# Will this change to a Trainium2 kernel pass its check?

The kernel runs 3 model parts in a row (starcoder3, gmlpb, pe) on the 8 cores of one Trainium2 chip. It is written with Tile and Bass and kept as a source tree under src/, which a build step joins into one file. The check builds it, runs it in the instruction-level simulator with the race detector on, and compares the outputs with a reference. The source before the change passes.

## The change

~~~diff
--- a/src/gmlp/enter.py
+++ b/src/gmlp/enter.py
@@ -44,7 +44,7 @@
             pe.wait(s.m["ghT"], s.m["win", b, side])
             for k in range(4):
                 for h in (0, 1):
-                    last = pe.e.matmul(ps[64 * h : 64 * h + 64, :256], lhsT=s.ghT[:, k], rhs=s.win[b][:, k, c + 256 * h : c + 256 * h + 256], start=False, stop=k == 3)
+                    last = pe.e.matmul(ps[64 * h : 64 * h + 64, :256], lhsT=s.ghT[:, k], rhs=s.win[b][:, c // 256 + h, k], start=False, stop=k == 3)
             act.wait(pe.mark(last), *s.m.get("uv_free", []))
             for h in (0, 1):
                 g = act.mark(act.e.activation(s.uv[to, 512 * j + 256 * h : 512 * j + 256 * h + 256], ps[64 * h : 64 * h + 64, :256], ACT.Gelu_apprx_tanh))
--- a/src/gmlp/gate.py
+++ b/src/gmlp/gate.py
@@ -58,7 +58,7 @@
     for k in range(12):
         pe.wait(thirds[k // 4])
         for h in (0, 1):
-            last = pe.e.matmul(ps[64 * h : 64 * h + 64, :256], lhsT=s.gpT[:, k], rhs=s.wout[b][:, k, 256 * h : 256 * h + 256], start=False, stop=k == 11)
+            last = pe.e.matmul(ps[64 * h : 64 * h + 64, :256], lhsT=s.gpT[:, k], rhs=s.wout[b][:, h, k], start=False, stop=k == 11)
     done = pe.mark(last)
     dve.wait(done)
     act.wait(done)
--- a/src/gmlp/order.py
+++ b/src/gmlp/order.py
@@ -7,39 +7,37 @@
     x, ready = s.y0[:64, :512], list(s.m["y0", 0])
     for b in (0, 1):
         enter.norm_in(s, b, x, ready)
-        if b == 0:
-            down.send(s, 0, 4, 1)
         fill(s, 11)
         enter.turn(s, b, ring)
         enter.seed(s, b, big)
         fill(s, 2)
         enter.project(s, b, big)
         if b == 0:
-            plan.load_win1(s, 1, (0, 1), [s.m["sv"], (s.pe, s.pe.n)])
-            down.own(s, 0, range(4, 5), s.down_ring, s.act)
+            plan.load_win(s, 1, 1, (0, 1), [s.m["sv"], (s.pe, s.pe.n)])
         else:
             down.settle(s)
-            down.send(s, 1, after=s.m["sv"])
-        fill(s, 8)
+            down.send(s, 0, 4, 1, after=s.m["sv"])
+            eplan.load(s, ("w_k", "w_q"), [s.m["sv"], s.m["wu_over"]])
+        fill(s, 7)
         pos.turn(s, b, ring)
-        fill(s, 8)
+        fill(s, 2)
         gate.mix(s, b, big)
         if b == 0:
-            plan.load_win1(s, 1, (2, 3), [s.m["gate"]])
-            plan.load_win1(s, 0, range(4), ())
+            plan.load_win(s, 1, 1, (2, 3), [s.m["gate"]])
+            plan.load_win(s, 1, 0, range(4), ())
             plan.load_rest1(s)
-            down.send_rows(s, 0, [s.m["gate"]])
+            eplan.load_bias(s)
         else:
-            down.send(s, 2, after=s.m["gate"])
+            down.own(s, 0, range(4, 5), s.down_ring, s.act)
         gate.seed(s, b, big, x, ready)
-        fill(s, 15)
+        fill(s, 12 - 2 * b)
         out = (s.gX, s.y1)[b]
         ready = gate.leave(s, b, s.banks.ring(1, 2, 3), out)
         x = out
-    eplan.load(s, ("w_up",), [s.m["gate"]])
+    eplan.load(s, ("w_v", "w_o"), [s.m["gate"]])
     gate.send(s, ready)
     down.settle(s)
-    eplan.load(s, ("w_down",), [s.m["all1", 0]])
+    eplan.load(s, ("w_up", "w_down"), [s.m["all1", 0]])
     eplan.load_scale(s, s.els, "ls_a", None)
     eplan.load_scale(s, s.elm, "ls_m", None)
     s.m["block1_over"] = [(s.pe, s.pe.n), (s.dve, s.dve.n), (s.act, s.act.n)]
--- a/src/gmlp/plan.py
+++ b/src/gmlp/plan.py
@@ -2,10 +2,13 @@
 from src.common.plan import region
 from src.gmlp.config import N
 def place(s):
-    s.win = [region(s, "F").take(f"win{b}", [128, 4, 3072]) for b in (0, 1)]
-    s.wout = [region(s, "C", 6144).take("wout0", [128, 12, 512]), region(s, "E", 15360).take("wout1", [128, 12, 512])]
+    s.win = [region(s, "F").take(f"win{b}", [128, 12, 4, 256]) for b in (0, 1)]
+    s.wout = [x.take(f"wout{b}", [128, 2, 12, 256]) for b, x in enumerate((region(s, "C", 6144), region(s, "E", 15360)))]
     d = region(s, "D")
     s.wpos_raw = d.take("wpos_raw", [128, 4, 512])
+    s.gs = [d.take(f"gs{b}", [128, 192]) for b in (0, 1)]
+    s.bs = [d.take(f"bs{b}", [128, 192]) for b in (0, 1)]
+    s.rows_a = d.take("rows_a", [128, 1024])
     old = region(s, "G", s.xown_byte)
     s.posT = [old.take(f"posT{b}", [128, 4, 512]) for b in (0, 1)]
     s.gX = d.take("gX", [64, 512])
@@ -13,34 +16,34 @@
     s.uv = d.take("uv", [128, 1536])
     s.sv, s.mixed = d.take("sv", [128, 4, 192]), d.take("mixed", [128, 4, 192])
     s.gate, s.gpT = d.take("gate", [64, 8, 192]), d.take("gpT", [128, 12, 64])
-    s.gs = [d.take(f"gs{b}", [128, 192]) for b in (0, 1)]
-    s.bs = [d.take(f"bs{b}", [128, 192]) for b in (0, 1)]
-    s.rows_a, s.rows_c = d.take("rows_a", [128, 1024]), region(s, "D", 28672).take("rows_c", [128, 1024])
-    s.y1 = region(s, "D", 27648).take("y1", [64, 512])
     s.gsm = d.take("gsm", [128, 48], F32)
+    d.at_ = max(d.at_, d.first + 20 * 1024)
+    s.rows_c, s.y1 = d.take("rows_c", [128, 1024]), d.take("y1", [64, 512])
+    assert d.at_ <= d.first + 24 * 1024
     s.bin_rows, s.bout_rows = [s.rows_a, s.rows_c], [s.rows_a[96:97, :512], s.rows_a[96:97, 512:]]
 def load_first(s, after):
     st, ins = s.stream, s.ins
-    s.m["win", 0, 0] = s.m["win", 0, 1] = st.slices(s.win[0], rows(ins[N + "w_in0"]), 1, after)
-    s.m["wout", 0] = st.slices(s.wout[0], rows(ins[N + "w_out0"]), 6)
+    s.sp.wait(*after)
+    for side in (1, 0):
+        load_win(s, 0, side, range(4), ())
+    for b in (0, 1):
+        s.m["wout", b] = [st.load(s.wout[b][:, h], rows(ins[N + f"w_out{b}"])[:, :, 256 * h : 256 * h + 256]) for h in (0, 1)]
 def _rows(s, out, b):
     return [s.stream.load(out[32 * i : 32 * i + 1, :], b[i * 1024 : (i + 1) * 1024].unsqueeze(0)) for i in range(3)]
-def load_second(s, up_over, quiet):
+def load_second(s, after):
     st, ins = s.stream, s.ins
-    s.sp.wait(*up_over)
+    s.sp.wait(*after)
     s.m["bin", 0] = _rows(s, s.rows_a, ins[N + "b_in0"])
-    s.sp.wait(*quiet)
     s.m["wpos", 0] = st.load(s.wpos_raw, rows(ins[N + "w_pos0"]))
     s.m["bout"] = [st.load(s.bout_rows[b], ins[N + f"b_out{b}"].unsqueeze(0)) for b in (0, 1)]
     s.m["gsbs"] = []
     for b in (0, 1):
         s.m["gsbs"] += [st.load(s.gs[b], ins[N + f"g_s{b}"].partition_broadcast(128)), st.load(s.bs[b], ins[N + f"b_s{b}"].partition_broadcast(128))]
-    s.m["wout", 1] = st.slices(s.wout[1], rows(ins[N + "w_out1"]), 6)
-def load_win1(s, side, ks, after):
+def load_win(s, b, side, ks, after):
     s.sp.wait(*after)
-    w, c = rows(s.ins[N + "w_in1"]), slice(1536 * side, 1536 * side + 1536)
+    w = rows(s.ins[N + f"w_in{b}"]).rearrange("p k (c f) -> p k c f", f=256)
     for k in ks:
-        s.m.setdefault(("win", 1, side), []).append(s.stream.load(s.win[1][:, k : k + 1, c], w[:, k : k + 1, c]))
+        s.m.setdefault(("win", b, side), []).append(s.stream.load(s.win[b][:, 6 * side : 6 * side + 6, k], w[:, k, 6 * side : 6 * side + 6]))
 def load_rest1(s):
     s.m["bin", 1] = _rows(s, s.rows_c, s.ins[N + "b_in1"])
     s.m["wpos", 1] = s.stream.load(s.wpos_raw, rows(s.ins[N + "w_pos1"]), s.m["pos_turned", 0])
--- a/src/gmlp/pos.py
+++ b/src/gmlp/pos.py
@@ -10,7 +10,7 @@
             last = pe.e.transpose(half(ps)[:, r * 128 : (r + 1) * 128], s.wpos_raw[:, p, r * 128 : (r + 1) * 128], s.c["ident"])
         done = pe.mark(last)
         reads.append(done)
-        clock.wait(done, s.m["residual_sent"], s.m["h_read"], s.m["folded", 0])
+        clock.wait(done, s.m["residual_sent"], s.m["h_read"], s.m["folded", 0, 0] if b else None)
         out, src = s.posT[b][:, :, p * 128 : (p + 1) * 128], half(ps)[:, :512].rearrange("p (r q) -> p r q", r=4)
         mark = clock.mark(clock.e.copy(out, src) if clock is s.act else clock.e.tensor_copy(out, src))
         ring.give(i, mark)
--- a/src/pe/mlp.py
+++ b/src/pe/mlp.py
@@ -7,7 +7,7 @@
         b, ps = ring.take(pe)
         pe.wait(s.m["e", "w_up"], s.m["eh2"])
         for k in range(8):
-            last = pe.e.matmul(ps[:, :T], lhsT=s.ew["w_up"][:, k, m * 128 : (m + 1) * 128], rhs=s.eh2[:, k], start=k == 0, stop=k == 7)
+            last = pe.e.matmul(ps[:, :T], lhsT=s.ew["w_up"][:, m, k], rhs=s.eh2[:, k], start=k == 0, stop=k == 7)
         blocks.append((b, ps[:, :T], pe.mark(last)))
     rstd, shift = s.espread[:, 0], s.espread[:, 1]
     dve.wait(*s.m["spread"], s.m["egw"])
@@ -29,7 +29,7 @@
             b, ps = ring.take(pe)
             pe.wait(s.m["e", "w_down"], s.m["ehid"])
             for k in range(4):
-                last = pe.e.matmul(ps, lhsT=s.ehid[:, k, t * 128 : (t + 1) * 128], rhs=s.ew["w_down"][:, k, j * 512 : (j + 1) * 512], start=k == 0, stop=k == 3)
+                last = pe.e.matmul(ps, lhsT=s.ehid[:, k, t * 128 : (t + 1) * 128], rhs=s.ew["w_down"][:, 2 * j : 2 * j + 2, k], start=k == 0, stop=k == 3)
             done = pe.mark(last)
             clock = s.dve if t % 2 else s.act
             clock.wait(done, *s.m["block1_over"])
--- a/src/pe/order.py
+++ b/src/pe/order.py
@@ -5,26 +5,26 @@
 from src.star.order import fill
 def run(s):
     B = s.banks.ring
-    own = lambda j, ring=s.down_ring, clock=s.act: down.own(s, j, range(5), ring, clock)
+    own = lambda j, ring: down.own(s, j, range(5), ring, s.act)
     consts.build_late(s)
     s.preload(ACT.Exp)
     qkv.tables(s, B(1, 2))
     fill(s, 31)
-    own(1)
     enter.own_columns(s, s.pid["pool"])
     plan.store_y1(s)
-    down.send(s, 3, after=s.m["all1", 0])
+    down.settle(s)
+    down.send(s, 1, after=s.m["all1", 0])
+    down.send_rows(s, 0)
+    down.send(s, 2)
     enter.normalise(s, [B(i) for i in (1, 2, 3, 4)])
-    down.send(s, 4)
     fill(s, 5)
     big, small = B(1, 2), B(3, 4)
-    sr, tr, mr = B(0, 7), B(3, 4), B(1)
+    sr, tr, mr = B(0, 2), B(3, 4), B(1)
     k, q = qkv.block(s, "w_k", big), qkv.block(s, "w_q", big)
     qkv.evacuate(s, "w_k", k, big, small)
     v = qkv.block(s, "w_v", big)
     qkv.evacuate(s, "w_q", q, big, small)
     qkv.evacuate(s, "w_v", v, big, small)
-    s.down_ring = B(5, 6, 2)
     for u in range(9):
         if u < 6:
             attend.scores(s, u, sr)
@@ -34,31 +34,40 @@
             attend.finish(s, u - 1)
         if u == 1:
             qkv.turn_v(s, small)
+        if u == 6:
+            down.settle(s)
+            down.send(s, 3)
         if u in (5, 8):
             attend.product(s, (u - 5) // 3, mr)
         if 2 <= u < 8:
             attend.turn(s, u - 2, tr)
     attend.send(s)
     s.preload(ACT.Gelu_apprx_tanh)
-    fill(s, 99)
-    down.settle(s)
-    own_ring, out_ring = B(0, 5), B(1, 2)
+    own_ring, out_ring = B(0, 1), B(2, 3)
+    own(1, own_ring)
     own(2, own_ring)
-    down.send_rows(s, 1, [s.m["emixall"]])
-    down.send(s, 5)
-    own(3, own_ring)
+    fill(s, 4)
     out.weight_sums(s, B(4))
     for t in range(3):
         out.tile(s, t, out_ring)
     out.send_stats(s)
-    out.send_x2(s, B(3))
-    own(4, own_ring)
-    out.statistics(s, [B(6), B(7)])
-    down.send_rows(s, 2, [s.m["eh2"]])
+    out.send_x2(s, B(4))
+    fill(s, 19)
+    out.statistics(s, [B(3), B(4)])
+    fill(s, 6)
+    down.settle(s)
+    down.send_rows(s, 1, [s.m["eh2"]])
+    down.send(s, 4)
+    own(3, own_ring)
+    fill(s, 99)
+    down.settle(s)
+    down.send(s, 5)
     mlp.up(s, B(1, 2, 3, 4))
     out.send_residual(s)
+    own(4, own_ring)
+    down.send_rows(s, 2)
+    mlp.down(s, B(4, 5, 6, 7))
     own(5, own_ring)
     down.send_rows(s, 3)
-    mlp.down(s, B(4, 5, 6, 7))
     mlp.own(s, B(1, 2))
 
--- a/src/pe/out.py
+++ b/src/pe/out.py
@@ -10,7 +10,7 @@
     pe.e.matmul(o, lhsT=s.c["ones"][0:1, :], rhs=s.ebo, start=True, stop=False)
     pe.wait(s.m["emixall"])
     for k in range(8):
-        last = pe.e.matmul(o, lhsT=s.emixall[:, k, t * 128 : (t + 1) * 128], rhs=s.ew["w_o"][:, k], start=False, stop=k == 7)
+        last = pe.e.matmul(o, lhsT=s.emixall[:, k, t * 128 : (t + 1) * 128], rhs=s.ew["w_o"][:, 0, k], start=False, stop=k == 7)
     done = pe.mark(last)
     slot, d = s.ehn.take(dve)
     dve.wait(done, s.m["els_a"], s.m["exown"])
@@ -45,7 +45,7 @@
     pe.wait(ready, s.m["e", "w_up"])
     for m in range(4):
         for k in range(8):
-            last = pe.e.matmul(ps[:, 2 * m : 2 * m + 2], lhsT=s.ew["w_up"][:, k, m * 128 : (m + 1) * 128], rhs=s.egb[:, k], start=k == 0, stop=k == 7)
+            last = pe.e.matmul(ps[:, 2 * m : 2 * m + 2], lhsT=s.ew["w_up"][:, m, k], rhs=s.egb[:, k], start=k == 0, stop=k == 7)
     done = pe.mark(last)
     dve.wait(done)
     dve.wait(dve.mark(dve.e.tensor_copy(s.egw, ps[:, :8].rearrange("p (m v) -> p m v", m=4))))
--- a/src/pe/plan.py
+++ b/src/pe/plan.py
@@ -5,7 +5,7 @@
 from src.pe.config import N, T, D, TILES
 def place(s):
     f, a, c, d = region(s, "F"), region(s, "A"), region(s, "C", 6144), region(s, "D")
-    s.ew = {n: a.take("e" + n, [128, k, m]) for n, k, m in (("w_k", 8, 128), ("w_q", 8, 128), ("w_v", 8, 128), ("w_o", 8, 128), ("w_up", 8, 512), ("w_down", 4, D))}
+    s.ew = {n: a.take("e" + n, sh) for n, sh in (("w_k", [128, 1, 8, 128]), ("w_q", [128, 1, 8, 128]), ("w_v", [128, 1, 8, 128]), ("w_o", [128, 1, 8, 128]), ("w_up", [128, 4, 8, 128]), ("w_down", [128, 4, 4, 256]))}
     s.all1 = c.take("all1", [128, 4, 512])
     s.emixall = c.take("emixall", [128, 8, T])
     s.els = c.take("els", [128, 128])
@@ -31,7 +31,7 @@
     s.elm = region(s, "E", 28672).take("elm", [48, D])
     s.ebo = region(s, "F", 24 * 1024 + 1536).take("ebo", [1, 128])
     s.all2 = [s.nc.dram_tensor(f"all2_{h}", [T, 512], s.y2.dtype) for h in range(2)]
-    s.out1 = s.nc.dram_tensor("out1", [512, 512], s.y2.dtype)
+    s.out1 = s.nc.dram_tensor("out1", [2, 512, 256], s.y2.dtype)
     g = region(s, "G", 2304, 4864)
     s.ecos, s.esin = g.take("ecos", [128, T]), g.take("esin", [128, T])
     s.eraw = [g.take(f"eraw{i}", [128, TILES, 32]) for i in range(2)]
@@ -47,13 +47,18 @@
     st, ins = s.stream, s.ins
     s.m["etab"] = [st.load(r, ins[N + n].rearrange("(p t) w -> p t w", p=128), after) for n, r in zip(("cos", "sin"), s.eraw)]
     s.m["ebo"] = st.load(s.ebo, ins[N + "b_o"].unsqueeze(0))
-    s.m["ebd"] = st.load(s.rows_c[96:97, :], ins[N + "b_down"].unsqueeze(0))
+def load_bias(s):
+    s.m["ebd"] = s.stream.load(s.rows_c[96:97, :], s.ins[N + "b_down"].unsqueeze(0))
 def load(s, names, after):
     s.sp.wait(*after)
     for n in names:
-        s.m["e", n] = s.stream.slices(s.ew[n], rows(s.ins[N + n]), 8)
+        w, src = s.ew[n], rows(s.ins[N + n])
+        f = w.shape[3]
+        s.m["e", n] = [s.stream.load(w[:, c], src[:, :, f * c : f * c + f]) for c in range(w.shape[1])]
 def load_scale(s, out, name, after):
     s.m["e" + name] = s.stream.load(out, s.ins[N + name].partition_broadcast(out.shape[0]), [after])
 def store_y1(s):
-    s.m["out1"] = s.stream.load(s.out1[:, :].rearrange("(i p) f -> p i f", p=128), s.all1, [s.m["all1", 0], s.m["all1", 3]])
+    ready = [s.m["all1", 0], s.m["all1", 3]]
+    for c in range(2):
+        s.m["out1"] = s.stream.load(s.out1[c].rearrange("(i p) f -> p i f", p=128), s.all1[:, :, 256 * c : 256 * c + 256], ready)
 
--- a/src/pe/qkv.py
+++ b/src/pe/qkv.py
@@ -11,7 +11,7 @@
     pe.wait(s.m["e", name])
     for k in (0, 4, 2, 6, 1, 5, 3, 7):
         pe.wait(s.m["ehT"][k])
-        last = pe.e.matmul(ps[:, :T], lhsT=s.ew[name][:, k], rhs=s.ehT[:, k], start=k == 0, stop=k == 7)
+        last = pe.e.matmul(ps[:, :T], lhsT=s.ew[name][:, 0, k], rhs=s.ehT[:, k], start=k == 0, stop=k == 7)
     return i, ps, pe.mark(last)
 def evacuate(s, name, acc, ring, rot_ring):
     i, ps, ready = acc
--- a/src/schedule.py
+++ b/src/schedule.py
@@ -50,9 +50,8 @@
 def finish(s, done):
     s.pool.wait(*s.exchange.last)
     s.pool.mark(s.pool.e.nop())
-    shown = {"out1": s.out1[:, :]}
-    for name, tensors in (("all0", s.all0), ("all2", s.all2)):
-        shown |= {(name, i): t[:, :] for i, t in enumerate(tensors)}
+    shown = {"out1": s.out1[:, :, :]}
+    shown |= {("all0", i): t[:, :, :] for i, t in enumerate(s.all0)} | {("all2", i): t[:, :] for i, t in enumerate(s.all2)}
     for key, t in shown.items():
         count, n = s.m[key]
         done[count.sem, n] = [t]
@@ -61,10 +60,12 @@
         done[e.sem, e.n] = []
     done[s.act.sem, s.act.n] = rest + [b[:] for b in s.arena.banks]
 def store(nc, s, outs):
+    by_columns = lambda t: t.rearrange("c t f -> t c f")
     for r, (f, n) in enumerate(down.ROWS):
-        nc.sync.dma_start(out=outs[0][:, f * 512 : (f + n) * 512], in_=s.all0[r][:, :])
+        out = outs[0][:, f * 512 : (f + n) * 512]
+        nc.sync.dma_start(out=out.rearrange("t (c f) -> t c f", f=256), in_=by_columns(s.all0[r][:, :, :]))
         if r == 0:
-            nc.sync.dma_start(out=outs[1], in_=s.out1[:, :])
+            nc.sync.dma_start(out=outs[1].rearrange("t (c f) -> t c f", f=256), in_=by_columns(s.out1[:, :, :]))
     for h in range(2):
         nc.sync.dma_start(out=outs[2][:, 512 * h : 512 * h + 512], in_=s.all2[h][:, :])
 
--- a/src/star/config.py
+++ b/src/star/config.py
@@ -4,5 +4,5 @@
 SCALE = 0.088388348
 A, B = (0, 384), (384, 256)
 PASSES = (A, B)
-CHUNKS = ((0, 2), (2, 3))
+CHUNKS = ((0, 2), (2, 2), (4, 1))
 
--- a/src/star/down.py
+++ b/src/star/down.py
@@ -6,18 +6,20 @@
 ROWS = ((0, 1), (1, 2), (3, 2), (5, 1))
 def place(s):
     b = region(s, "B")
-    s.wd = [b.take(f"wd{j}", [128, 6, 512]) for j in range(6)]
+    s.wd = [b.take(f"wd{j}", [128, 2, 6, 256]) for j in range(6)]
     s.bd80 = region(s, "E").take("bd80", [80, D])
     s.part = [region(s, "E", 5120 * (j % SLOTS)).take(f"part{j}", [128, TILES, 512]) for j in range(6)]
-    s.got = [region(s, "G", s.xown_byte).take("got0", [128, TILES, 512])]
-    s.got += [region(s, "B", 6144 * (j - 1)).take(f"got{j}", [128, TILES, 512]) for j in range(1, 5)]
-    s.got += [region(s, "D", 14336).take("got5", [128, TILES, 512])]
+    s.got = [region(s, "G", s.xown_byte + 4096).take("got0", [128, TILES, 512])]
+    s.got += [region(s, x, at).take(f"got{j}", [128, TILES, 512]) for j, x, at in ((1, "B", 0), (2, "B", 6144), (3, "D", 24576), (4, "B", 12288), (5, "D", 14336))]
     s.y0 = region(s, "C").take("y0", [80, D])
-    s.all0 = [s.nc.dram_tensor(f"all0_{r}", [640, 512 * n], s.y0.dtype) for r, (_, n) in enumerate(ROWS)]
-def load(s, after):
+    s.all0 = [s.nc.dram_tensor(f"all0_{r}", [2 * n, 640, 256], s.y0.dtype) for r, (_, n) in enumerate(ROWS)]
+def load(s, blocks, after):
+    s.sp.wait(*after)
+    for j in blocks:
+        c = 512 * j
+        s.m["wd", j] = [s.stream.load(s.wd[j][:, h], rows(s.ins[N + "w_down"])[:, :, c + 256 * h : c + 256 * h + 256]) for h in range(2)]
+def load_bias(s, after):
     s.m["bd80"] = s.stream.load(s.bd80, s.ins[N + "b_down"].partition_broadcast(80), after)
-    w = rows(s.ins[N + "w_down"])
-    s.m["wd"] = [s.stream.load(s.wd[j], w[:, :, 512 * j : 512 * j + 512]) for j in range(6)]
 def send_residual(s):
     s.m["x2s"] = s.exchange.scatter("x2", s.x2s, s.x2, "R (S p) i f -> S (i p) R f", [s.m["x2", t] for t in range(TILES)])
     s.m["residual_sent"] = s.exchange.read
@@ -29,11 +31,11 @@
     pe = s.pe
     c = next(i for i, (f, n) in enumerate(CHUNKS) if f <= t < f + n)
     b, ps = ring.take(pe)
-    pe.wait(s.m["hid", c], s.m["wd"][j])
+    pe.wait(s.m["hid", c], s.m["wd", j])
     for k in range(6):
         if k:
             yield
-        last = pe.e.matmul(ps, lhsT=s.hid[:, k, t * 128 : (t + 1) * 128], rhs=s.wd[j][:, k], start=k == 0, stop=k == 5)
+        last = pe.e.matmul(ps, lhsT=s.hid[:, k, t * 128 : (t + 1) * 128], rhs=s.wd[j][:, :, k], start=k == 0, stop=k == 5)
     done = pe.mark(last)
     def empty():
         over = (s.m["mixall_read"], s.m.get("x2b"), s.m["part_sent", j - SLOTS] if j >= SLOTS else None)
@@ -64,11 +66,11 @@
     out, src = s.y0[first:rows, js], ps[first:]
     done = clock.mark(clock.e.copy(out, src) if clock is s.act else clock.e.tensor_copy(out, src))
     ring.give(b, done)
-    s.m["folded", j] = mark
+    s.m["folded", j, tiles[0]] = mark
     s.m["y0", j] = [*s.m.get(("y0", j), []), done]
 def send_rows(s, r, after=()):
     f, w = ROWS[r]
-    out = s.all0[r][:, :].rearrange("(i s p) f -> s i p f", s=8, p=16)
+    out = s.all0[r][:, :, :].rearrange("c (i s p) f -> s i p c f", s=8, p=16)
     ready = [*(m for j in range(f, f + w) for m in s.m["y0", j]), *after]
     s.m["all0", r] = s.exchange.to_root(f"y0_{r}", lambda rank: [(out[rank], s.y0[:, f * 512 : (f + w) * 512])], ready)
 
--- a/src/star/order.py
+++ b/src/star/order.py
@@ -107,6 +107,8 @@
     wo = B(0, 1)
     for _ in range(5):
         next(s.attention)
+    kv_over = [*(s.m["acc", 1, j] for j in range(3)), s.m["vT", 1], s.m["kv_read", 1], s.m["rows_gone"]]
+    s.sp.wait(*kv_over)
     for t in range(5):
         for third, _ in enumerate(out.tile(s, t, wo)):
             next(s.attention, None)
@@ -115,45 +117,50 @@
         norm2.send_stats(s, t)
         if t:
             norm2.normalise(s, t - 1)
+        if t < 4:
+            down.load(s, [t], [s.m["mixall", t]])
     s.preload(ACT.Gelu_apprx_tanh)
     s.m["mixall_read"] = [(s.pe, s.pe.n)]
     attention_over = [(s.pe, s.pe.n), (s.dve, s.dve.n), (s.act, s.act.n), (s.pool, s.pool.n), *s.m["mix_read"]]
+    down.load_bias(s, s.m["mixall_read"])
+    down.load(s, [4], ())
     ring = B(2, 3, 4)
-    up.block(s, 0, 0, ring)
-    norm2.turn(s, 2, s.flip_ring)
-    norm2.normalise(s, 4)
-    up.block(s, 0, 1, ring)
-    norm2.turn(s, 3, s.flip_ring)
-    up.block(s, 0, 2, ring)
-    norm2.turn(s, 4, s.flip_ring)
-    down.send_residual(s)
-    for m in range(3, 6):
-        up.block(s, 0, m, ring)
-    down.load(s, [s.m["h2", 4], *s.m["mixall_read"], *(s.m["acc", 1, j] for j in range(3)), s.m["vT", 1], s.m["kv_read", 1]])
-    gplan.load_first(s, attention_over)
-    down.add_bias(s)
     s.down_ring = B(5, 6, 7, 0)
     for m in range(6):
-        up.block(s, 1, m, ring)
-        if m == 4:
-            for t in range(2):
-                _partial(s, t)
+        _whole(s, up.block(s, 0, m, ring))
+        if m < 3:
+            norm2.turn(s, 2 + m, s.flip_ring)
+        if m == 0:
+            norm2.normalise(s, 4)
+        if m == 2:
+            down.send_residual(s)
+    up0_over = [(s.pe, s.pe.n)]
+    down.load(s, [5], [s.m["h2", 4]])
+    gplan.load_first(s, attention_over)
+    gplan.load_second(s, up0_over)
+    eplan.load_early(s, [(s.act, s.act.n)])
+    down.add_bias(s)
+    for m in range(6):
+        _whole(s, up.block(s, 1, m, ring))
+        if m == 1:
+            for t in (0, 1):
+                _whole(s, down.partial(s, 0, t, s.down_ring, (s.dve, s.act)[t]))
             down.send(s, 0, 0, 2)
-    up_over = [(s.pe, s.pe.n), (s.act, s.act.n)]
     for t in (2, 3):
-        _partial(s, t)
+        _whole(s, down.partial(s, 0, t, s.down_ring, (s.dve, s.act)[t - 2]))
     down.send(s, 0, 2, 2)
-    gplan.load_second(s, up_over, s.m["got", 0])
-    eplan.load_early(s, up_over)
-    eplan.load(s, ("w_k", "w_q", "w_v", "w_o"), ())
     s.bulk = _bulk(s)
-    fill(s, 11)
+    fill(s, 13)
     down.own(s, 0, range(4), s.down_ring, s.act)
-def _partial(s, t):
-    for _ in down.partial(s, 0, t, s.down_ring, (s.dve, s.act)[t % 2]):
+def _whole(s, steps):
+    for _ in steps:
         pass
     down.settle(s)
 def _bulk(s):
+    for m in range(6):
+        down.settle(s)
+        yield from up.block(s, 2, m, s.down_ring)
+    s.m["wu_over"] = (s.pe, s.pe.n)
     for j, t in [(0, 4)] + [(j, t) for j in range(1, 6) for t in range(5)]:
         down.settle(s)
         yield from down.partial(s, j, t, s.down_ring, s.act)
--- a/src/star/up.py
+++ b/src/star/up.py
@@ -15,10 +15,15 @@
     b, ps = ring.take(pe)
     pe.wait(*(s.m["h2", t] for t in range(f, f + n)))
     for k in range(24):
+        if k and k % 4 == 0:
+            yield
         pe.wait(s.m["wu"][k])
         last = pe.e.matmul(ps[:, :w], lhsT=s.wu[:, k, m * 128 : (m + 1) * 128], rhs=s.h2[:, f : f + n, k // 3, k % 3], start=k == 0, stop=k == 23)
     done = pe.mark(last)
-    act.wait(done)
-    s.m["hid", c] = act.mark(act.e.activation(s.hid[:, m, t0 : t0 + w], ps[:, :w], ACT.Gelu_apprx_tanh, bias=col(s, N + "b_up", m), scale=1.0))
-    ring.give(b, s.m["hid", c])
+    def empty():
+        act.wait(done)
+        s.m["hid", c] = act.mark(act.e.activation(s.hid[:, m, t0 : t0 + w], ps[:, :w], ACT.Gelu_apprx_tanh, bias=col(s, N + "b_up", m), scale=1.0))
+        ring.give(b, s.m["hid", c])
+    s.unsettled = empty
+    yield
 
~~~

## Review

The diff moves tiles in regions B, D and G and calls region with byte offsets in src/gmlp/plan.py and src/star/down.py. Which tiles are placed in each region, and at which offsets?

~~~text
$ grep -rnE 'region\(|\.take\(f?"|take\("e"|def region|REGION|\.at_' src
src/pe/plan.py:7:    f, a, c, d = region(s, "F"), region(s, "A"), region(s, "C", 6144), region(s, "D")
src/pe/plan.py:8:    s.ew = {n: a.take("e" + n, [128, k, m]) for n, k, m in (("w_k", 8, 128), ("w_q", 8, 128), ("w_v", 8, 128), ("w_o", 8, 128), ("w_up", 8, 512), ("w_down", 4, D))}
src/pe/plan.py:9:    s.all1 = c.take("all1", [128, 4, 512])
src/pe/plan.py:10:    s.emixall = c.take("emixall", [128, 8, T])
src/pe/plan.py:11:    s.els = c.take("els", [128, 128])
src/pe/plan.py:12:    under = lambda x, name, shape, dtype=F32: region(s, "F", x).take(name, shape, dtype)
src/pe/plan.py:13:    at = a.at_ - a.first
src/pe/plan.py:14:    s.etmp = Ring([region(s, "A", at + 3072 * i).take(f"etmp{i}", [128, 2, T], F32) for i in range(2)])
src/pe/plan.py:15:    s.ehT, s.eh2 = a.take("ehT", [128, 8, T]), a.take("eh2", [128, 8, T])
src/pe/plan.py:16:    s.erows = under(f.at_ - f.first, "erows", [2, 2, T], BF)
src/pe/plan.py:18:    s.ev = f.take("ev", [128, TILES, 128])
src/pe/plan.py:19:    s.espread = under(f.at_ - f.first, "espread", [128, 2, T])
src/pe/plan.py:20:    s.exn = Ring([f.take(f"exn{i}", [128, 512]) for i in range(3)])
src/pe/plan.py:21:    s.epT = Ring([f.take(f"epT{i}", [128, TILES, T]) for i in range(2)])
src/pe/plan.py:23:    s.ewide = [None, under(f.at_ - f.first, "ewide1", [128, TILES, 128], BF)]
src/pe/plan.py:24:    s.ehown, s.emix = f.take("ehown", [128, T]), f.take("emix", [128, T])
src/pe/plan.py:25:    s.ex2, s.exown = f.take("ex2", [128, TILES, 128]), f.take("exown", [128, TILES, 128])
src/pe/plan.py:26:    s.ehid, s.ex2s = f.take("ehid", [128, 4, T]), f.take("ex2s", [48, 8, 128])
src/pe/plan.py:27:    s.ehn = Ring([f.take(f"ehn{i}", [128, 128]) for i in range(2)])
src/pe/plan.py:28:    assert f.at_ - f.first <= 24 * 1024
src/pe/plan.py:29:    s.ejunk = region(s, "F", 24 * 1024 + 1792).take("ejunk", [128, 128])
src/pe/plan.py:30:    s.epart, s.egot, s.y2 = d.take("epart", [128, TILES, D]), d.take("egot", [128, TILES, D]), d.take("y2", [48, D])
src/pe/plan.py:31:    s.elm = region(s, "E", 28672).take("elm", [48, D])
src/pe/plan.py:32:    s.ebo = region(s, "F", 24 * 1024 + 1536).take("ebo", [1, 128])
src/pe/plan.py:35:    g = region(s, "G", 2304, 4864)
src/pe/plan.py:36:    s.ecos, s.esin = g.take("ecos", [128, T]), g.take("esin", [128, T])
src/pe/plan.py:37:    s.eraw = [g.take(f"eraw{i}", [128, TILES, 32]) for i in range(2)]
src/pe/plan.py:38:    q = region(s, "G", s.xown_byte, s.xown_byte + 4096)
src/pe/plan.py:39:    r = region(s, "G", s.xown_byte + 8192, s.q_byte)
src/pe/plan.py:40:    s.ewide[0] = r.take("ewide0", [128, TILES, 128])
src/pe/plan.py:41:    s.e_rope = [Ring([x.take(f"erope_{n}{i}", [128, T]) for i in range(2)]) for n, x in zip("sab", (q, q, r))]
src/pe/plan.py:42:    s.est, s.egot_st, s.etot = q.take("est", [128, TILES, 2], F32), q.take("egot_st", [128, 8, TILES, 2], F32), q.take("etot", [128, TILES, 2], F32)
src/pe/plan.py:43:    s.egb, s.egw, s.evals = q.take("egb", [128, 8, 2]), q.take("egw", [128, 4, 2], F32), q.take("evals", [128, TILES, 2], F32)
src/pe/plan.py:44:    s.ehilo = q.take("ehilo", [128, TILES, 2, 2])
src/pe/plan.py:45:    s.esmall, s.eln = q.take("esmall", [128, 3, TILES], F32), q.take("eln", [128, TILES, 8], F32)
src/schedule.py:29:    g = s.g = region(s, "G")
src/schedule.py:32:    s.cos, s.sin = g.take("cos", [128, 640]), g.take("sin", [128, 640])
src/schedule.py:33:    small = g.take("small", [128, 8], F32)
src/schedule.py:35:    s.comb = g.take("comb", [128, 144])
src/schedule.py:36:    s.ga, s.ba = g.take("ga", [128, 24]), g.take("ba", [128, 24])
(117 lines in all)
~~~

The list stopped at 40 of 117 lines; it showed tiles of src/pe/plan.py and part of src/schedule.py, and neither the region sizes nor the src/star tiles. From the star placements: which tiles stand in B, D, E and G?

~~~text
$ grep -rnE 'region\(|[.]take\(|def region|def take|REGIONS|KB|1024|_byte' src/star
src/star/down.py:8:    b = region(s, "B")
src/star/down.py:9:    s.wd = [b.take(f"wd{j}", [128, 6, 512]) for j in range(6)]
src/star/down.py:10:    s.bd80 = region(s, "E").take("bd80", [80, D])
src/star/down.py:11:    s.part = [region(s, "E", 5120 * (j % SLOTS)).take(f"part{j}", [128, TILES, 512]) for j in range(6)]
src/star/down.py:12:    s.got = [region(s, "G", s.xown_byte).take("got0", [128, TILES, 512])]
src/star/down.py:13:    s.got += [region(s, "B", 6144 * (j - 1)).take(f"got{j}", [128, TILES, 512]) for j in range(1, 5)]
src/star/down.py:14:    s.got += [region(s, "D", 14336).take("got5", [128, TILES, 512])]
src/star/down.py:15:    s.y0 = region(s, "C").take("y0", [80, D])
src/star/down.py:31:    b, ps = ring.take(pe)
src/star/first.py:7:    f, b, d = region(s, "F"), region(s, "B"), region(s, "D")
src/star/first.py:8:    s.x = Ring([f.take(f"xin{i}", [128, D]) for i in range(4)])
src/star/first.py:9:    s.wq = b.take("wq", [128, 24, 384])
src/star/first.py:10:    s.wk, s.wv = s.early.take("wk", [128, 24, 32]), s.early.take("wv", [128, 24, 32])
src/star/first.py:11:    s.hT = (d.take("hTa", [128, 24, 384]), d.take("hTb", [128, 24, 256]))
src/star/first.py:12:    s.ln_junk = region(s, "D", 18432).take("ln_junk", [128, D])
src/star/first.py:13:    s.gab = s.early.take("gab", [128, 2, 24], F32)
src/star/first.py:14:    s.ln_small = s.early.take("ln_small", [128, TILES, 44], F32)
src/star/first.py:65:        c = x[:, piece * 1024 : (piece + 1) * 1024]
src/star/first.py:71:        b, ps = ring.take(s.pe)
src/star/norm2.py:9:    t = region(s, "G", 2304, 2304 + 2560)
src/star/norm2.py:10:    s.norm_st = t.take("norm_st", [128, TILES, 2], F32)
src/star/norm2.py:11:    s.norm_got = [t.take(f"norm_got{i}", [128, 8, 2], F32) for i in range(TILES)]
src/star/norm2.py:12:    s.norm_c = [t.take(f"norm_c{i}", [128, 7], F32) for i in range(TILES)]
src/star/norm2.py:13:    s.hn = Ring([t.take(f"hn{i}", [128, 384]) for i in range(2)])
src/star/norm2.py:14:    s.hown = [s.g.take(f"hown{i}", [128, 3, 128]) for i in range(TILES)]
src/star/norm2.py:15:    s.h2 = region(s, "D").take("h2", [128, TILES, 8, 3, 128])
src/star/norm2.py:21:    slot, hn = s.hn.take(dve)
src/star/norm2.py:27:    b, ps = ring.take(pe)
src/star/order.py:39:    accs = [B(j).take(s.pe) for j in range(4)]
src/star/up.py:6:    s.wu = region(s, "A").take("wu", [128, 24, 768])
src/star/up.py:7:    q = region(s, "G", s.q_byte)
src/star/up.py:8:    s.hid = q.take("hid", [128, 6, T])
src/star/up.py:15:    b, ps = ring.take(pe)
src/star/attend.py:7:    f = region(s, "F")
src/star/attend.py:9:    s.pT = Ring([f.take(f"pT{i}", [128, 4, 3, 128]) for i in range(2)])
src/star/attend.py:10:    s.mix = [f.take(f"mix{t}", [128, 3, 128]) for t in range(TILES)]
src/star/attend.py:11:    e = region(s, "E")
src/star/attend.py:12:    s.mixall = [e.take(f"mixall{t}", [128, 8, 3, 128]) for t in range(TILES)]
src/star/attend.py:21:    b, ps = ring.take(pe)
src/star/attend.py:50:    b, ps = ring.take(pe)
(61 lines in all)
~~~

The diff imports region from src/common/plan.py. What base, limit and size does each region letter have?

~~~text
$ cat -n src/common/plan.py | sed -n '1,60p'
1	from src.common.arena import Region
2	from src.common.kit import KB
3	SPANS = {
4	    "G": (0, 30),
5	    "A": (30, 66),
6	    "B": (66, 102),
7	    "C": (102, 120),
8	    "D": (120, 150),
9	    "E": (150, 180),
10	    "F": (180, 206),
11	}
12	def region(s, span, first=0, last=None):
13	    a, b = SPANS[span]
14	    return Region(s.arena, a * KB + first, a * KB + last if last else b * KB)
~~~

The src/star grep stopped at 40 of 61 lines; with src/common/plan.py it placed h2 at the start of D, wu in A, and norm2's small tiles at G byte 2304. Hazards: load_early now waits an Act mark alone; h2 and wu live longer; got0 moved. Who last uses the norm2 tiles, on which engines?

~~~text
$ cat -n src/star/norm2.py | sed -n '1,80p'
1	from src.common import norm
2	from src.common.banks import half
3	from src.common.clock import Ring
4	from src.common.kit import F32, ALU
5	from src.common.plan import region
6	from src.common.vectors import col
7	from src.star.config import N, TILES, D
8	def place(s):
9	    t = region(s, "G", 2304, 2304 + 2560)
10	    s.norm_st = t.take("norm_st", [128, TILES, 2], F32)
11	    s.norm_got = [t.take(f"norm_got{i}", [128, 8, 2], F32) for i in range(TILES)]
12	    s.norm_c = [t.take(f"norm_c{i}", [128, 7], F32) for i in range(TILES)]
13	    s.hn = Ring([t.take(f"hn{i}", [128, 384]) for i in range(2)])
14	    s.hown = [s.g.take(f"hown{i}", [128, 3, 128]) for i in range(TILES)]
15	    s.h2 = region(s, "D").take("h2", [128, TILES, 8, 3, 128])
16	def send_stats(s, t):
17	    s.m["stats", t] = s.exchange.gather(f"st{t}", s.norm_got[t], s.norm_st[:, t], "R p t -> S p R t", [s.m["x2", t]])
18	def normalise(s, t):
19	    dve, c = s.dve, s.norm_c[t]
20	    norm.finish1(s, s.norm_got[t], c, D, s.m["stats", t])
21	    slot, hn = s.hn.take(dve)
22	    mark = dve.mark(dve.e.tensor_scalar(hn, s.x2[:, t], c[:, 0:1], c[:, 3:4], ALU.subtract, ALU.mult))
23	    s.m["hn", t] = (slot, hn, mark)
24	def turn(s, t, ring):
25	    pe = s.pe
26	    slot, hn, mark = s.m["hn", t]
27	    b, ps = ring.take(pe)
28	    pe.wait(mark)
29	    for m in range(3):
30	        last = pe.e.transpose(half(ps)[:, m * 128 : (m + 1) * 128], hn[:, m * 128 : (m + 1) * 128], s.c["ident"])
31	    done = pe.mark(last)
32	    s.hn.give(slot, done)
33	    s.dve.wait(done)
34	    for m in range(3):
35	        mark = s.dve.mark(s.dve.e.tensor_scalar(s.hown[t][:, m], half(ps)[:, m * 128 : (m + 1) * 128], col(s, N + "g_m", m), col(s, N + "b_m", m), ALU.mult, ALU.add))
36	    ring.give(b, mark)
37	    s.m["h2", t] = s.exchange.gather(f"h{t}", s.h2[:, t], s.hown[t], "R p h t -> S p R h t", [mark])
38	    s.m["h_read"] = [*s.m.get("h_read", []), s.exchange.read]
~~~

norm2.py: hn is read by pe at line 30 before dve makes hown, and h2 is gathered from hown, so the h2 4 wait ahead on sp follows the last hn read. Next, from the diff of down.py: how do part, got and y0 carry their waits, and which slots does part use?

~~~text
$ cat -n src/star/down.py | sed -n '1,80p'
1	from src.common.fold import fold
2	from src.common.kit import ALU, rows
3	from src.common.plan import region
4	from src.star.config import N, CHUNKS, TILES, D
5	SLOTS = 3
6	ROWS = ((0, 1), (1, 2), (3, 2), (5, 1))
7	def place(s):
8	    b = region(s, "B")
9	    s.wd = [b.take(f"wd{j}", [128, 6, 512]) for j in range(6)]
10	    s.bd80 = region(s, "E").take("bd80", [80, D])
11	    s.part = [region(s, "E", 5120 * (j % SLOTS)).take(f"part{j}", [128, TILES, 512]) for j in range(6)]
12	    s.got = [region(s, "G", s.xown_byte).take("got0", [128, TILES, 512])]
13	    s.got += [region(s, "B", 6144 * (j - 1)).take(f"got{j}", [128, TILES, 512]) for j in range(1, 5)]
14	    s.got += [region(s, "D", 14336).take("got5", [128, TILES, 512])]
15	    s.y0 = region(s, "C").take("y0", [80, D])
16	    s.all0 = [s.nc.dram_tensor(f"all0_{r}", [640, 512 * n], s.y0.dtype) for r, (_, n) in enumerate(ROWS)]
17	def load(s, after):
18	    s.m["bd80"] = s.stream.load(s.bd80, s.ins[N + "b_down"].partition_broadcast(80), after)
19	    w = rows(s.ins[N + "w_down"])
20	    s.m["wd"] = [s.stream.load(s.wd[j], w[:, :, 512 * j : 512 * j + 512]) for j in range(6)]
21	def send_residual(s):
22	    s.m["x2s"] = s.exchange.scatter("x2", s.x2s, s.x2, "R (S p) i f -> S (i p) R f", [s.m["x2", t] for t in range(TILES)])
23	    s.m["residual_sent"] = s.exchange.read
24	def add_bias(s):
25	    x = s.x2s.rearrange("p R f -> p (R f)")
26	    s.dve.wait(s.m["x2s"], s.m["bd80"])
27	    s.m["x2b"] = s.dve.mark(s.dve.e.tensor_tensor(x, x, s.bd80, ALU.add))
28	def partial(s, j, t, ring, clock):
29	    pe = s.pe
30	    c = next(i for i, (f, n) in enumerate(CHUNKS) if f <= t < f + n)
31	    b, ps = ring.take(pe)
32	    pe.wait(s.m["hid", c], s.m["wd"][j])
33	    for k in range(6):
34	        if k:
35	            yield
36	        last = pe.e.matmul(ps, lhsT=s.hid[:, k, t * 128 : (t + 1) * 128], rhs=s.wd[j][:, k], start=k == 0, stop=k == 5)
37	    done = pe.mark(last)
38	    def empty():
39	        over = (s.m["mixall_read"], s.m.get("x2b"), s.m["part_sent", j - SLOTS] if j >= SLOTS else None)
40	        clock.wait(done, *over)
41	        out = s.part[j][:, t]
42	        mark = clock.mark(clock.e.copy(out, ps) if clock is s.act else clock.e.tensor_copy(out, ps))
43	        ring.give(b, mark)
44	        s.m["partial", j, t] = mark
45	    s.unsettled = empty
46	    yield
47	def settle(s):
48	    empty, s.unsettled = s.unsettled, None
49	    if empty:
50	        empty()
51	def send(s, j, t0=0, n=TILES, after=None):
52	    marks = [s.m["partial", j, t] for t in range(t0, t0 + n)]
53	    if (j, t0) == (0, 0):
54	        marks.append(s.exchange.signal("free", [s.m["residual_sent"], *s.m["h_read"]]))
55	    tiles = slice(t0, t0 + n)
56	    mark = s.exchange.scatter(f"dn{j}_{t0}", s.got[j][:, tiles], s.part[j][:, tiles], "R (S p) i f -> S (R p) i f", [*marks, after])
57	    s.m.setdefault(("got", j), []).append(mark)
58	    s.m.setdefault(("part_sent", j), []).append(s.exchange.read)
59	def own(s, j, tiles, ring, clock):
60	    js, first, rows = slice(j * 512, (j + 1) * 512), 16 * tiles[0], 16 * (tiles[-1] + 1)
61	    res = s.x2s.rearrange("p R f -> p (R f)")[:rows, js]
62	    b, ps, mark = fold(s, s.got[j], tiles, rows, s.m["got", j], ring, res, s.m["x2b"])
63	    clock.wait(mark)
64	    out, src = s.y0[first:rows, js], ps[first:]
65	    done = clock.mark(clock.e.copy(out, src) if clock is s.act else clock.e.tensor_copy(out, src))
66	    ring.give(b, done)
67	    s.m["folded", j] = mark
68	    s.m["y0", j] = [*s.m.get(("y0", j), []), done]
69	def send_rows(s, r, after=()):
70	    f, w = ROWS[r]
71	    out = s.all0[r][:, :].rearrange("(i s p) f -> s i p f", s=8, p=16)
72	    ready = [*(m for j in range(f, f + w) for m in s.m["y0", j]), *after]
73	    s.m["all0", r] = s.exchange.to_root(f"y0_{r}", lambda rank: [(out[rank], s.y0[:, f * 512 : (f + w) * 512])], ready)
~~~

down.py: send's free signal at line 54 covers h_read and residual_sent, part slot reuse waits on part_sent, and wd fills the 36 KB of B. The diff now loads wd while star/order.py's attention still advances. Which tiles stand in B, early and G, and what sets kv_read, rows_gone, mixall and mix_read?

~~~text
$ grep -rnE 'region\(s, "B"|[^a-z]b\.take\(|s\.early|rows_gone|kv_read|"vT"|s\.m\["mixall|"mix_read|xown|q_byte|kv_byte|def fill|block1_over' src
src/pe/mlp.py:35:            clock.wait(done, *s.m["block1_over"])
src/pe/plan.py:25:    s.ex2, s.exown = f.take("ex2", [128, TILES, 128]), f.take("exown", [128, TILES, 128])
src/pe/plan.py:38:    q = region(s, "G", s.xown_byte, s.xown_byte + 4096)
src/pe/plan.py:39:    r = region(s, "G", s.xown_byte + 8192, s.q_byte)
src/pe/enter.py:8:    s.pool.wait(s.m["all1", 0], s.m["block1_over"])
src/pe/enter.py:9:    s.m["exown"] = s.pool.mark(s.pool.e.tensor_copy(s.exown, from_))
src/pe/enter.py:12:    dve.wait(s.m["all1", 0], s.m["block1_over"])
src/pe/enter.py:28:    act.wait(s.m["block1_over"])
src/pe/out.py:16:    dve.wait(done, s.m["els_a"], s.m["exown"])
src/pe/out.py:20:    x2 = dve.mark(dve.e.scalar_tensor_tensor(s.ex2[:, t], d, 1.0, s.exown[:, t], ALU.mult, ALU.add, accum_out=s.est[:, t, 0:1]))
src/schedule.py:37:    early = s.early = region(s, "B", 28 * 1024)
src/schedule.py:43:    s.q_byte = g.at_ - g.first
src/common/consts.py:3:def fill(s, t, value, *cuts):
src/gmlp/order.py:45:    s.m["block1_over"] = [(s.pe, s.pe.n), (s.dve, s.dve.n), (s.act, s.act.n)]
src/gmlp/plan.py:9:    old = region(s, "G", s.xown_byte)
src/star/down.py:8:    b = region(s, "B")
src/star/down.py:9:    s.wd = [b.take(f"wd{j}", [128, 6, 512]) for j in range(6)]
src/star/down.py:12:    s.got = [region(s, "G", s.xown_byte).take("got0", [128, TILES, 512])]
src/star/down.py:13:    s.got += [region(s, "B", 6144 * (j - 1)).take(f"got{j}", [128, TILES, 512]) for j in range(1, 5)]
src/star/down.py:39:        over = (s.m["mixall_read"], s.m.get("x2b"), s.m["part_sent", j - SLOTS] if j >= SLOTS else None)
src/star/first.py:7:    f, b, d = region(s, "F"), region(s, "B"), region(s, "D")
src/star/first.py:9:    s.wq = b.take("wq", [128, 24, 384])
src/star/first.py:10:    s.wk, s.wv = s.early.take("wk", [128, 24, 32]), s.early.take("wv", [128, 24, 32])
src/star/first.py:13:    s.gab = s.early.take("gab", [128, 2, 24], F32)
src/star/first.py:14:    s.ln_small = s.early.take("ln_small", [128, TILES, 44], F32)
src/star/order.py:59:    s.m["rows_gone"] = [(s.dve, s.dve.n), (s.pe, s.pe.n)]
src/star/order.py:119:    s.m["mixall_read"] = [(s.pe, s.pe.n)]
src/star/order.py:120:    attention_over = [(s.pe, s.pe.n), (s.dve, s.dve.n), (s.act, s.act.n), (s.pool, s.pool.n), *s.m["mix_read"]]
src/star/order.py:132:    down.load(s, [s.m["h2", 4], *s.m["mixall_read"], *(s.m["acc", 1, j] for j in range(3)), s.m["vT", 1], s.m["kv_read", 1]])
src/star/order.py:160:def fill(s, n):
src/star/up.py:7:    q = region(s, "G", s.q_byte)
src/star/attend.py:13:    s.m["mix_read"] = []
src/star/attend.py:33:            e.wait(s.m["rows_gone"])
src/star/attend.py:61:    s.m["mixall", t] = s.exchange.gather(f"mix{t}", s.mixall[t], s.mix[t], "R p h t -> S p R h t", [s.m["mix", t]])
src/star/attend.py:62:    s.m["mix_read"].append(s.exchange.read)
src/star/qkv.py:11:    s.q, s.k, s.vT, s.v = (g.take(n, sh) for n, sh in (("q", [128, 3, T]), ("k", [128, T]), ("vT", [128, T]), ("v", [128, 5, 128])))
src/star/qkv.py:16:    c = region(s, "B", 18432)
src/star/qkv.py:70:    s.m["kv_read", p] = s.exchange.read
src/star/qkv.py:78:    s.m["vT", p] = act.mark(act.e.activation(s.vT[:, t0 : t0 + n], whole[:, 1], ACT.Identity, bias=col(s, N + "b_v"), scale=1.0))
src/star/qkv.py:99:    s.pe.wait(s.m["vT", p])
(46 lines in all)
~~~

q, k, vT and v stand in G, and B holds wq, a qkv tile from byte 18432 and early from 28 KB; rows_gone is set at line 59 of src/star/order.py. In the end of that file, what runs between the old and new loads, and how many steps does fill take?

~~~text
$ cat -n src/star/order.py | sed -n '92,170p'
92	def _units(s):
93	    for u in range(18):
94	        if u < 15:
95	            attend.scores(s, u, s.score_ring)
96	            attend.start(s, u, s.score_ring)
97	        if u >= 3 and u % 3 == 2:
98	            attend.product(s, (u - 5) // 3, s.mix_ring)
99	            attend.send(s, (u - 5) // 3)
100	        if 1 <= u < 16:
101	            attend.finish(s, u - 1)
102	        if 2 <= u < 17:
103	            attend.turn(s, u - 2, s.flip_ring)
104	        yield
105	def back(s):
106	    B = s.banks.ring
107	    wo = B(0, 1)
108	    for _ in range(5):
109	        next(s.attention)
110	    for t in range(5):
111	        for third, _ in enumerate(out.tile(s, t, wo)):
112	            next(s.attention, None)
113	            if t in (2, 3) and third == 0:
114	                norm2.turn(s, t - 2, s.flip_ring)
115	        norm2.send_stats(s, t)
116	        if t:
117	            norm2.normalise(s, t - 1)
118	    s.preload(ACT.Gelu_apprx_tanh)
119	    s.m["mixall_read"] = [(s.pe, s.pe.n)]
120	    attention_over = [(s.pe, s.pe.n), (s.dve, s.dve.n), (s.act, s.act.n), (s.pool, s.pool.n), *s.m["mix_read"]]
121	    ring = B(2, 3, 4)
122	    up.block(s, 0, 0, ring)
123	    norm2.turn(s, 2, s.flip_ring)
124	    norm2.normalise(s, 4)
125	    up.block(s, 0, 1, ring)
126	    norm2.turn(s, 3, s.flip_ring)
127	    up.block(s, 0, 2, ring)
128	    norm2.turn(s, 4, s.flip_ring)
129	    down.send_residual(s)
130	    for m in range(3, 6):
131	        up.block(s, 0, m, ring)
132	    down.load(s, [s.m["h2", 4], *s.m["mixall_read"], *(s.m["acc", 1, j] for j in range(3)), s.m["vT", 1], s.m["kv_read", 1]])
133	    gplan.load_first(s, attention_over)
134	    down.add_bias(s)
135	    s.down_ring = B(5, 6, 7, 0)
136	    for m in range(6):
137	        up.block(s, 1, m, ring)
138	        if m == 4:
139	            for t in range(2):
140	                _partial(s, t)
141	            down.send(s, 0, 0, 2)
142	    up_over = [(s.pe, s.pe.n), (s.act, s.act.n)]
143	    for t in (2, 3):
144	        _partial(s, t)
145	    down.send(s, 0, 2, 2)
146	    gplan.load_second(s, up_over, s.m["got", 0])
147	    eplan.load_early(s, up_over)
148	    eplan.load(s, ("w_k", "w_q", "w_v", "w_o"), ())
149	    s.bulk = _bulk(s)
150	    fill(s, 11)
151	    down.own(s, 0, range(4), s.down_ring, s.act)
152	def _partial(s, t):
153	    for _ in down.partial(s, 0, t, s.down_ring, (s.dve, s.act)[t % 2]):
154	        pass
155	    down.settle(s)
156	def _bulk(s):
157	    for j, t in [(0, 4)] + [(j, t) for j in range(1, 6) for t in range(5)]:
158	        down.settle(s)
159	        yield from down.partial(s, j, t, s.down_ring, s.act)
160	def fill(s, n):
161	    down.settle(s)
162	    for _ in range(n):
163	        next(s.bulk, None)
~~~

Still open is what early and G hold, since wd4 and wd5 reach into the bytes from 28 KB of B. In src/schedule.py, which the grep pointed to at lines 29 to 43, where are the G offsets up to q_byte set, and what does early hold?

~~~text
$ cat -n src/schedule.py | sed -n '18,62p'
18	        place(s)
19	        done = {}
20	        with tc.tile_critical(name="all", done=done):
21	            star.front(s)
22	            star.back(s)
23	            gmlp.run(s)
24	            pe.run(s)
25	            finish(s, done)
26	        with tc.If(s.pid["sp"] == 0):
27	            store(tc.nc, s, outs)
28	def place(s):
29	    g = s.g = region(s, "G")
30	    consts.place(s, g)
31	    vectors.place(s, g)
32	    s.cos, s.sin = g.take("cos", [128, 640]), g.take("sin", [128, 640])
33	    small = g.take("small", [128, 8], F32)
34	    s.sink, s.eps, s.half, s.bq_scaled = small[:, 0:1], small[:, 1:2], small[:, 2:5], small[:, 5:8]
35	    s.comb = g.take("comb", [128, 144])
36	    s.ga, s.ba = g.take("ga", [128, 24]), g.take("ba", [128, 24])
37	    early = s.early = region(s, "B", 28 * 1024)
38	    s.wide = [early.take(f"wide{i}", [128, 5, 128]) for i in range(2)]
39	    s.raw_tables = [early.take(n + "_raw", [128, 5, 64]) for n in ("cos", "sin")]
40	    first.place(s)
41	    out.place(s)
42	    norm2.place(s)
43	    s.q_byte = g.at_ - g.first
44	    qkv.place(s)
45	    up.place(s)
46	    attend.place(s)
47	    down.place(s)
48	    gplan.place(s)
49	    eplan.place(s)
50	def finish(s, done):
51	    s.pool.wait(*s.exchange.last)
52	    s.pool.mark(s.pool.e.nop())
53	    shown = {"out1": s.out1[:, :]}
54	    for name, tensors in (("all0", s.all0), ("all2", s.all2)):
55	        shown |= {(name, i): t[:, :] for i, t in enumerate(tensors)}
56	    for key, t in shown.items():
57	        count, n = s.m[key]
58	        done[count.sem, n] = [t]
59	    rest = [t[:] for t in s.arena.placed]
60	    for e in (s.pe, s.act, s.dve, s.pool):
61	        done[e.sem, e.n] = []
62	    done[s.act.sem, s.act.n] = rest + [b[:] for b in s.arena.banks]
~~~

src/star/order.py and the up.py diff give 36 steps for chunk 2 (6 blocks of 6 yields), then 6 per partial. The diff drops the down_ring change in src/pe/order.py and gives attention's scores banks 0 and 2. Where is down_ring set, and where else does bulk advance?

~~~text
$ grep -rnE 'down_ring|s\.bulk|import .*fill|^ +fill\(|class Banks|def ring|last_free|def take|def give|flip_ring =|s\.fillers' src
src/pe/order.py:5:from src.star.order import fill
src/pe/order.py:8:    own = lambda j, ring=s.down_ring, clock=s.act: down.own(s, j, range(5), ring, clock)
src/pe/order.py:12:    fill(s, 31)
src/pe/order.py:19:    fill(s, 5)
src/pe/order.py:27:    s.down_ring = B(5, 6, 2)
src/pe/order.py:32:            fill(s, 3)
src/pe/order.py:43:    fill(s, 99)
src/common/clock.py:30:    def take(self, clock):
src/common/clock.py:40:    def give(self, i, *marks):
src/common/arena.py:24:    def take(self, name, shape, dtype=BF):
src/common/banks.py:2:class Banks:
src/common/banks.py:6:    def ring(self, *ids):
src/common/banks.py:11:    def take(self, clock):
src/common/banks.py:18:    def give(self, i, *marks):
src/common/softmax.py:9:def rings(region, name, width):
src/gmlp/order.py:4:from src.star.order import fill
src/gmlp/order.py:6:    ring, big, s.down_ring = s.banks.ring(1, 2), s.banks.ring(3, 4, 0), s.banks.ring(5, 6, 7)
src/gmlp/order.py:12:        fill(s, 11)
src/gmlp/order.py:15:        fill(s, 2)
src/gmlp/order.py:19:            down.own(s, 0, range(4, 5), s.down_ring, s.act)
src/gmlp/order.py:23:        fill(s, 8)
src/gmlp/order.py:25:        fill(s, 8)
src/gmlp/order.py:35:        fill(s, 15)
src/star/order.py:135:    s.down_ring = B(5, 6, 7, 0)
src/star/order.py:149:    s.bulk = _bulk(s)
src/star/order.py:150:    fill(s, 11)
src/star/order.py:151:    down.own(s, 0, range(4), s.down_ring, s.act)
src/star/order.py:153:    for _ in down.partial(s, 0, t, s.down_ring, (s.dve, s.act)[t % 2]):
src/star/order.py:159:        yield from down.partial(s, j, t, s.down_ring, s.act)
src/star/order.py:163:        next(s.bulk, None)
~~~

src/gmlp/order.py line 6 sets down_ring to banks 5, 6, 7, so banks 0 and 2 are free of bulk. Steps: 13+34+32+31=110 before send 1 and 2 (102 needed). Who waits on wout, folded and wd, and who uses ewide0 and the first erope_b tile, which now lie over got0 tile 4 from xown_byte+8192?

~~~text
$ grep -rnE '"wout"|"folded"|ewide|e_rope|rope_ring|[^a-z]c\.take\(|c\.at_|"etab"|\["wd"|"hid"|"gsbs"|"bout"|s\.x2s|s\.x2, |s\.xown_byte =|class Stream|def slices|def place_stream|gh, |ghT =|"gh"' src
src/pe/plan.py:9:    s.all1 = c.take("all1", [128, 4, 512])
src/pe/plan.py:10:    s.emixall = c.take("emixall", [128, 8, T])
src/pe/plan.py:11:    s.els = c.take("els", [128, 128])
src/pe/plan.py:23:    s.ewide = [None, under(f.at_ - f.first, "ewide1", [128, TILES, 128], BF)]
src/pe/plan.py:40:    s.ewide[0] = r.take("ewide0", [128, TILES, 128])
src/pe/plan.py:41:    s.e_rope = [Ring([x.take(f"erope_{n}{i}", [128, T]) for i in range(2)]) for n, x in zip("sab", (q, q, r))]
src/pe/plan.py:48:    s.m["etab"] = [st.load(r, ins[N + n].rearrange("(p t) w -> p t w", p=128), after) for n, r in zip(("cos", "sin"), s.eraw)]
src/pe/qkv.py:7:    s.m["etables"] = rope.tables(s, s.eraw, s.m["etab"], TILES, 32, False, s.ewide, ring, (s.ecos, s.esin))
src/pe/qkv.py:25:    slot, q = s.e_rope[0].take(dve)
src/pe/qkv.py:29:    done = rope.apply(s, s.c["rot_pair"], s.m["rot_pair"], q, mark, s.ecos, s.esin, s.m["etables"], out, rot_ring, s.e_rope[1:])
src/pe/qkv.py:30:    s.e_rope[0].give(slot, done)
src/common/stream.py:3:class Stream:
src/common/stream.py:15:    def slices(self, out, in_, step, after=()):
src/common/softmax.py:13:    ci, c = r.c.take(dve)
src/gmlp/pos.py:13:        clock.wait(done, s.m["residual_sent"], s.m["h_read"], s.m["folded", 0])
src/gmlp/gate.py:8:    dve.wait(s.m["sv"], *s.m["gsbs"])
src/gmlp/gate.py:34:    s.pe.wait(s.m["bout"], *ready)
src/gmlp/gate.py:57:    pe.wait(s.m["wout", b])
src/gmlp/plan.py:12:    s.gxn, s.ghT = d.take("gxn", [64, 512]), d.take("ghT", [128, 4, 64])
src/gmlp/plan.py:25:    s.m["wout", 0] = st.slices(s.wout[0], rows(ins[N + "w_out0"]), 6)
src/gmlp/plan.py:34:    s.m["bout"] = [st.load(s.bout_rows[b], ins[N + f"b_out{b}"].unsqueeze(0)) for b in (0, 1)]
src/gmlp/plan.py:35:    s.m["gsbs"] = []
src/gmlp/plan.py:37:        s.m["gsbs"] += [st.load(s.gs[b], ins[N + f"g_s{b}"].partition_broadcast(128)), st.load(s.bs[b], ins[N + f"b_s{b}"].partition_broadcast(128))]
src/gmlp/plan.py:38:    s.m["wout", 1] = st.slices(s.wout[1], rows(ins[N + "w_out1"]), 6)
src/star/down.py:20:    s.m["wd"] = [s.stream.load(s.wd[j], w[:, :, 512 * j : 512 * j + 512]) for j in range(6)]
src/star/down.py:22:    s.m["x2s"] = s.exchange.scatter("x2", s.x2s, s.x2, "R (S p) i f -> S (i p) R f", [s.m["x2", t] for t in range(TILES)])
src/star/down.py:25:    x = s.x2s.rearrange("p R f -> p (R f)")
src/star/down.py:32:    pe.wait(s.m["hid", c], s.m["wd"][j])
src/star/down.py:61:    res = s.x2s.rearrange("p R f -> p (R f)")[:rows, js]
src/star/down.py:67:    s.m["folded", j] = mark
src/star/up.py:8:    s.hid = q.take("hid", [128, 6, T])
src/star/up.py:22:    s.m["hid", c] = act.mark(act.e.activation(s.hid[:, m, t0 : t0 + w], ps[:, :w], ACT.Gelu_apprx_tanh, bias=col(s, N + "b_up", m), scale=1.0))
src/star/up.py:23:    ring.give(b, s.m["hid", c])
src/star/qkv.py:15:    s.x2s = region(s, "G", at).take("x2s", [80, 8, 384])
src/star/qkv.py:17:    s.wkv_own = c.take("wkv_own", [128, 25, 64])
src/star/qkv.py:18:    s.kv_own = [c.take(f"kv_own{p}", [64 * h, n // h]) for p, ((_, n), h) in enumerate(zip(PASSES, HALVES))]
src/star/qkv.py:19:    s.kv_all = [c.take(f"kv_all{p}", [128, 2, h, n // h]) for p, ((_, n), h) in enumerate(zip(PASSES, HALVES))]
src/star/out.py:7:    s.wo = c.take("wo", [128, 24, 384])
src/star/out.py:8:    s.xown_byte = g.at_ - g.first
~~~

ewide goes to rope.tables and e_rope 0 to dve; with gxn and ghT counted, rows_c begins at D 21184 and y1 ends at 24256, below got3 and h2 tile 4 at 24576. src/star/qkv.py lines 15 to 19 place wkv_own, kv_own and kv_all from B 18432. Which engines read kv_all last, and do acc, vT and kv_read order them before wd3?

~~~text
$ cat -n src/star/qkv.py | sed -n '8,87p'
8	HALVES = (1, 2)
9	def place(s):
10	    g = s.g
11	    s.q, s.k, s.vT, s.v = (g.take(n, sh) for n, sh in (("q", [128, 3, T]), ("k", [128, T]), ("vT", [128, T]), ("v", [128, 5, 128])))
12	    at = g.at_ - g.first
13	    s.rope_s = Ring([g.take(f"rope_s{i}", [128, 384]) for i in range(4)])
14	    s.rope_a, s.rope_b = (Ring([g.take(f"rope_{n}{i}", [128, 384]) for i in range(2)]) for n in "ab")
15	    s.x2s = region(s, "G", at).take("x2s", [80, 8, 384])
16	    c = region(s, "B", 18432)
17	    s.wkv_own = c.take("wkv_own", [128, 25, 64])
18	    s.kv_own = [c.take(f"kv_own{p}", [64 * h, n // h]) for p, ((_, n), h) in enumerate(zip(PASSES, HALVES))]
19	    s.kv_all = [c.take(f"kv_all{p}", [128, 2, h, n // h]) for p, ((_, n), h) in enumerate(zip(PASSES, HALVES))]
20	def own_weights(s):
21	    s.dve.wait(*s.m["wkv"])
22	    for i, w in enumerate((s.wk, s.wv)):
23	        mark = s.dve.mark(s.dve.e.tensor_copy(s.wkv_own[:, :24, 32 * i : 32 * i + 32], w))
24	    s.m["wkv_own"] = [mark, s.m["wkv_pad"]]
25	def pad_weights(s):
26	    s.m["wkv_pad"] = s.pool.mark(s.pool.e.memset(s.wkv_own[:, 24], 0.0))
27	def _kv(s, p, k, ps):
28	    n = PASSES[p][1] // HALVES[p]
29	    if HALVES[p] == 1:
30	        w = s.wkv_own.rearrange("p k c -> p (k c)")[:, 64 * k : 64 * k + 128]
31	        return s.pe.e.matmul(ps[:, :n], lhsT=w, rhs=s.hT[p][:, k], start=k == 0, stop=k == 23)
32	    w = s.wkv_own[:, k]
33	    for h in range(HALVES[p]):
34	        last = s.pe.e.matmul(ps[64 * h : 64 * h + 64, :n], lhsT=w, rhs=s.hT[p][:, k, h * n : (h + 1) * n], start=k == 0, stop=k == 23)
35	    return last
36	def chunk(s, p, k, accs):
37	    pe = s.pe
38	    pe.wait(s.m["h", p][k], s.m["wkv_own"], s.m["wq"][k])
39	    n = PASSES[p][1]
40	    last = _kv(s, p, k, accs[3][1])
41	    if k == 23:
42	        s.m["kv", p] = pe.mark(last)
43	    for j in range(3):
44	        last = pe.e.matmul(accs[j][1][:, :n], lhsT=s.wq[:, k, j * 128 : (j + 1) * 128], rhs=s.hT[p][:, k], start=k == 0, stop=k == 23)
45	        if k == 23:
46	            s.m["acc", p, j] = pe.mark(last)
47	def block(s, p, j, ring):
48	    pe = s.pe
49	    n = PASSES[p][1]
50	    i, ps = ring.take(pe)
51	    for k in range(24):
52	        pe.wait(s.m["h", p][k])
53	        if j is None:
54	            last = _kv(s, p, k, ps)
55	        else:
56	            last = pe.e.matmul(ps[:, :n], lhsT=s.wq[:, k, j * 128 : (j + 1) * 128], rhs=s.hT[p][:, k], start=k == 0, stop=k == 23)
57	        if j is not None and k % 8 == 7 and k < 23:
58	            yield
59	    s.m[("kv", p) if j is None else ("acc", p, j)] = pe.mark(last)
60	    yield i, ps
61	def send_kv(s, p, i, ps, ring):
62	    n = PASSES[p][1] // HALVES[p]
63	    s.dve.wait(s.m["kv", p])
64	    mark = s.dve.mark(s.dve.e.tensor_copy(s.kv_own[p], ps[: 64 * HALVES[p], :n]))
65	    ring.give(i, mark)
66	    def parts_of(rank):
67	        to = slice(32 * (rank % 4), 32 * (rank % 4) + 32)
68	        return [(s.kv_all[p][to, v, h], s.kv_own[p][64 * h + 32 * v : 64 * h + 32 * v + 32, :]) for v in range(2) for h in range(HALVES[p])]
69	    s.m["kv_all", p] = s.exchange.to_group(f"kv{p}", parts_of, [mark])
70	    s.m["kv_read", p] = s.exchange.read
71	def receive_kv(s, p):
72	    act, (t0, n) = s.act, PASSES[p]
73	    act.wait(s.m["kv_all", p], s.m["vec"])
74	    whole = s.kv_all[p].rearrange("p v h t -> p v (h t)")
75	    slot, k = s.rope_s.take(act)
76	    mark = act.mark(act.e.activation(k[:, :n], whole[:, 0], ACT.Identity, bias=col(s, N + "b_k"), scale=1.0))
77	    s.m["raw_qk", p, None] = (slot, k, mark)
78	    s.m["vT", p] = act.mark(act.e.activation(s.vT[:, t0 : t0 + n], whole[:, 1], ACT.Identity, bias=col(s, N + "b_v"), scale=1.0))
79	def evacuate(s, p, j, i, ps, ring):
80	    n, act = PASSES[p][1], s.act
81	    act.wait(s.m["acc", p, j], s.m["vec"])
82	    slot, q = s.rope_s.take(act)
83	    mark = act.mark(act.e.activation(q[:, :n], ps[:, :n], ACT.Identity, bias=s.bq_scaled[:, j : j + 1], scale=SCALE))
84	    ring.give(i, mark)
85	    s.m["raw_qk", p, j] = (slot, q, mark)
86	def rotate(s, p, j, ring):
87	    slot, q, mark = s.m["raw_qk", p, j]
~~~

receive_kv reads kv_all on act at lines 76 and 78, so vT 1 covers both, and acc 1 covers wq; that closes B below 24576. In the diff store_y1 keeps just the last mark of two loads, and load_early starts sooner. In src/common/stream.py, how are semaphores and counts given to loads, and does a later mark cover an earlier one?

~~~text
$ cat -n src/common/stream.py | sed -n '1,40p'
1	from src.common.clock import Count
2	RING = 10
3	class Stream:
4	    def __init__(self, tc, sp):
5	        self.sp, self.n = sp, 0
6	        self.lanes = [Count(tc, f"lane{i}") for i in range(RING)]
7	        self.last = [None] * RING
8	    def load(self, out, in_, after=()):
9	        lane = self.n % RING
10	        self.sp.wait(self.last[lane], *after)
11	        mark = self.lanes[lane].add(self.sp.e.dma_start(out=out, in_=in_), 16)
12	        self.last[lane] = mark
13	        self.n += 1
14	        return mark
15	    def slices(self, out, in_, step, after=()):
16	        marks, total = [], out.shape[1]
17	        for k in range(0, total, step):
18	            n = min(step, total - k)
19	            marks += [self.load(out[:, k : k + n], in_[:, k : k + n], after)] * n
20	        return marks
~~~

stream.py answers that consecutive loads take different lanes of 10 and that a mark names its own lane, so the out1 mark of the diff names the second half alone. These lines do not show whether DMAs of the one sp queue count as ordered. The writer of ewide0 and most uses of the early tiles under wd4 and wd5 were not read either.

## Verdict

1. Up chunk 2 (h2 tile 4, D 24576 to 30720) moves into bulk. It takes 6*6=36 steps; by wu_over fill has run 13+34+13=60, so the key exists. gmlp's D tiles end at 24256, below tile 4.
2. got3 lies on tile 4; send 3 comes at step 133 or later against 132 needed, likely long after every core's chunk 2.
3. load_second covers D 0 to 7680, h2 tiles 0 and 1, after chunk 0 on pe. rows_c lies on tile 3, but sp has waited for gate.
4. load_early puts eraw at G 3840 to 4224, over hn1. sp has waited for h2 4 and the pe mark, which follow the last hn read.
5. wd0 to wd3 load during attention over wq, wkv_own and kv_all; acc, vT and kv_read of pass 1 cover the readers. wd4 waits for mixall_read, wd5 for h2 4; likely enough for early.
6. got0 now covers posT1 with tiles 0 to 3 (folded 0,0 is waited) and ewide0 with tile 4, folded before block 1 ends; the writer of ewide0 was not read, likely ordered.
7. down_ring is banks 5, 6, 7, so sr on 0 and 2 meets no bulk bank.
8. Open: out1 keeps the second load's mark, on another lane than the first. Both loads and the store are on sp's queue; likely ordered, though the queue alone does not order a read after a write. This risk weighs most.

Forecast: passes.

## The check

~~~text
tile_stack_starcoder3_gmlpb_pe.py: 39 modules, 1836 lines
Relative error of output 0 in the simulator: 5.228e-03
Relative error of output 1 in the simulator: 7.930e-03
Relative error of output 2 in the simulator: 8.590e-03
1 passed
~~~

## What the pass rests on

The check passed, so the two loads of out1 raised no race; why is not shown. The earlier load_second now rests on up0_over: its tiles at D 0 to 7680 lie on h2 tiles 0 and 1, which pe reads up to the last block of chunk 0. Is that pe mark what orders them?

up0_over is the pe mark after the six blocks of up chunk 0, which read h2 tiles 0 and 1 at D 0 to 12288. load_second writes rows_a, wpos_raw, gs and bs into D 0 to 7680. Without the mark, sp has waited for h2 4 and attention_over, both of which come before blocks 3 to 5 of chunk 0, so the DMA writes are unordered with the pe reads of h2. The race detector should name a RaceCondition between a load and a matmul.

~~~diff
--- a/src/star/order.py
+++ b/src/star/order.py
@@ -137,7 +137,7 @@
     up0_over = [(s.pe, s.pe.n)]
     down.load(s, [5], [s.m["h2", 4]])
     gplan.load_first(s, attention_over)
-    gplan.load_second(s, up0_over)
+    gplan.load_second(s, ())
     eplan.load_early(s, [(s.act, s.act.n)])
     down.add_bias(s)
     for m in range(6):
~~~

Data race: the build should succeed and the run should stop with a RaceCondition between an sp DMA write into D bytes 0 to 7680, likely rows_a, and pe matmuls of chunk 0 that read h2.

~~~text
tile_stack_starcoder3_gmlpb_pe.py: 39 modules, 1836 lines
E   concourse.bass_interp.WorkerRaceCondition: Worker process crashed during simulation: 1 (exit code 1), 2 (exit code 1), 3 (exit code 1), 4 (exit code 1), 5 (exit code 1), 6 (exit code 1), 7 (exit code 1), 8 (exit code 1)
E   Worker 1 raised bass_rust.RaceCondition: Single-core race (core 0)
E   WRITE(timed_kernel/rows_a_223) without proper synchronization with prior op READ(timed_kernel/h2_151) which is PE instruction #713, but this WRITE is only synchronized with PE instructions through #664. The current op is SDMA packets on HWDGE queue of SP (qSPDynamicHW) engines 0 (#67 on engine 0).
E   Prior Instruction I-16327 :  PE Matmult wait:S[act]>=77 out=[dt.float32@bank4_set:[[512, 128], [1, 256]]] in=[dt.bfloat16@timed_kernel/h2_151_set:[[15360, 128], [3072, 2], [1, 128]], dt.bfloat16@timed_kernel/wu_170_set+640:[[18432, 128], [1, 128]]] start_tensor_calc=True stop_tensor_calc=False tile_size=(128, 128) tile_position=(0, 0)  layer=timed_kernel
E   Current Instruction I-16391 :  SP DMACopy wait:S[lane7]>=64 out=[dt.bfloat16@timed_kernel/rows_a_223_set:[[1024, 1], [1, 1024]]] in=[dt.bfloat16@gmlpb_b_in0_set:[[1024, 1], [1, 1024]]] queue=qSPDynamicHW mode=Copy oob_is_err=True cce_op=AluOpType.bypass single_packet=False ant_dge_precooked=True  update:S[lane7]+=16 layer=timed_kernel
E   Prior READ AP: PhysicalAccessPattern(ap=[[15360, 128], [3072, 2], [1, 128]], offset=0, dtype=dt.bfloat16, dynamic_ap_info=None, memref='timed_kernel/h2_151', memsetref='timed_kernel/h2_151_set', shape_register=None, bass_ap=None)
E   Current WRITE AP: PhysicalAccessPattern(ap=[[1024, 1], [1, 1024]], offset=0, dtype=dt.bfloat16, dynamic_ap_info=None, memref='timed_kernel/rows_a_223', memsetref='timed_kernel/rows_a_223_set', shape_register=None, bass_ap=None)
E   Shadow view of prior READ:1122
E   Shadow view of current WRITE:1474
E   Prior Instruction Traceback:
E     File "test_sim_stack_starcoder3_gmlpb_pe.py", line 1161, in test_tile_stack_starcoder3_gmlpb_pe
E       _rtest()
E     File "test_sim_stack_starcoder3_gmlpb_pe.py", line 867, in test_tile_stack_starcoder3_gmlpb_pe
E       _ret = tile_stack_starcoder3_gmlpb_pe_kernel(tc, ins, outs)
E     File "src/main.py:16, in tile_stack_starcoder3_gmlpb_pe_kernel
E       schedule__run(tc, {k: whole(v) for k, v in ins.items()}, [whole(o) for o in outs])
E     File "src/schedule.py:22, in schedule__run
E       star_order__back(s)
E     File "src/star/order.py:130, in star_order__back
E       star_order___whole(s, star_up__block(s, 0, m, ring))
E     File "src/star/order.py:156, in star_order___whole
E       for _ in steps:
E     File "src/star/up.py:21, in star_up__block
E       last = pe.e.matmul(ps[:, :w], lhsT=s.wu[:, k, m * 128 : (m + 1) * 128], rhs=s.h2[:, f : f + n, k // 3, k % 3], start=k == 0, stop=k == 23)
E   Current Instruction Traceback:
E     File "test_sim_stack_starcoder3_gmlpb_pe.py", line 1161, in test_tile_stack_starcoder3_gmlpb_pe
E       _rtest()
E     File "test_sim_stack_starcoder3_gmlpb_pe.py", line 867, in test_tile_stack_starcoder3_gmlpb_pe
E       _ret = tile_stack_starcoder3_gmlpb_pe_kernel(tc, ins, outs)
E     File "src/main.py:16, in tile_stack_starcoder3_gmlpb_pe_kernel
E       schedule__run(tc, {k: whole(v) for k, v in ins.items()}, [whole(o) for o in outs])
E     File "src/schedule.py:22, in schedule__run
E       star_order__back(s)
E     File "src/star/order.py:140, in star_order__back
E       gmlp_plan__load_second(s, ())
E     File "src/gmlp/plan.py:36, in gmlp_plan__load_second
E       s.m["bin", 0] = gmlp_plan___rows(s, s.rows_a, ins[gmlp_config__N + "b_in0"])
E     File "src/gmlp/plan.py:32, in gmlp_plan___rows
E       return [s.stream.load(out[32 * i : 32 * i + 1, :], b[i * 1024 : (i + 1) * 1024].unsqueeze(0)) for i in range(3)]
E     File "src/common/stream.py:11, in load
E       mark = self.lanes[lane].add(self.sp.e.dma_start(out=out, in_=in_), 16)
E   caused by RuntimeError: in instruction I-16391: OpDebugInfo(OpDebugInfoData { op_name: None, tensorizer_id: None, filename: Some("tile_stack_starcoder3_gmlpb_pe.py"), lineno: Some(199), bass_funcname: Some("common_stream__Stream.load"), kernel_name: Some("test_tile_stack_starcoder3_gmlpb_pe:timed_kernel"), 
E   (The other workers' errors are in this exception's `raised`, and on stderr.)
1 failed
~~~

## Why

In src/star/order.py the changed kernel hands up0_over, the pe mark taken after the six blocks of up chunk 0, to load_second in src/gmlp/plan.py, where sp waits for it before loading rows_a and wpos_raw over bytes of h2 in D. With that wait removed, the run ended in a RaceCondition: the write of rows_a was synchronized with PE instructions only through #664, while the prior read of h2 was PE instruction #713, a chunk 0 matmul. The runs do not isolate the other moves, such as got0, the wd loads, or out1 in store_y1, which keeps the mark of the second load alone. In these versions, the loads of load_second over h2 bytes held where sp first waited for a pe mark set after the matmuls reading those bytes, and the rows_a load raced where that wait was missing.

Read before the verdict: src/common/plan.py:1-60, src/star/norm2.py:1-80, src/star/down.py:1-80, src/star/order.py:92-170, src/schedule.py:18-62, src/star/qkv.py:8-87, src/common/stream.py:1-40.
